# Will this change to a Trainium2 kernel pass its check?

The kernel runs 3 model parts in a row (gemma270, modernb, openelm) on the 8 cores of one Trainium2 chip. It is written with Tile and Bass and kept as a source tree under src/, which a build step joins into one file. The check builds it, runs it in the instruction-level simulator with the race detector on, and compares the outputs with a reference. The source before the change passes.

## The change

~~~diff
--- a/src/common/consts.py
+++ b/src/common/consts.py
@@ -37,20 +37,20 @@
 def where(core):
     table = core.nc.inline_tensor(row_positions(), name="row_positions")
     core.nc.gpsimd.dma_start(out=core.tile("where")[:], in_=tokens.own(core, table[:, :, :], core.pool_pid))
-def load_tables(core):
-    nc = core.nc
-    table = nc.inline_tensor(np.concatenate([rotation(), owners()], axis=1), name="tables")
+def table_load(core):
+    table = core.nc.inline_tensor(np.concatenate([rotation(), owners()], axis=1), name="tables")
+    return core.tile("tables"), [((slice(0, P),), table[:, :])]
+def unpack_tables(core):
     raw = core.tile("tables")
-    nc.scalar.dma_start(out=raw[:], in_=table[:, :])
-    nc.vector.tensor_copy(core.tile("turn")[:], raw[:, 0:P])
-    nc.vector.tensor_copy(core.tile("owner")[:], raw[:, P : P + 4])
-def gain_rows(core, name, first, rows):
-    tile = core.tile(name)
+    core.nc.vector.tensor_copy(core.tile("turn")[:], raw[:, 0:P])
+    core.nc.vector.tensor_copy(core.tile("owner")[:], raw[:, P : P + 4])
+def gain_pieces(first, rows):
+    pieces = []
     for ap, row, count, copies in rows:
         span = P // copies
         for c in range(copies):
-            core.nc.scalar.dma_start(out=tile[row - first : row - first + count, c * span : (c + 1) * span], in_=ap)
-    return tile
+            pieces.append(((slice(row - first, row - first + count), slice(c * span, (c + 1) * span)), ap))
+    return pieces
 def gain_columns(core, rows, first, last):
     n = last - first
     ps = core.arena.bank(7, [n], BF16)
--- a/src/common/stream.py
+++ b/src/common/stream.py
@@ -1,3 +1,4 @@
+from concourse import mybir
 RING = 6
 class Stream:
     def __init__(self, core):
@@ -5,16 +6,27 @@
         self.tiles = {}
         self.sems = [core.tc.alloc_semaphore(f"load{i}") for i in range(RING)]
         self.count = 0
-    def load(self, name, source, shape, parts=128):
-        core = self.core
-        t = core.arena.chunk(name, shape, parts=parts)
-        pieces = source if isinstance(source, list) else [((slice(0, parts),), source)]
+        self.held = []
+    def into(self, tile, pieces):
+        nc = self.core.nc
         sem = self.sems[self.count % RING]
         self.count += 1
-        with core.tc.tile_critical(name=f"load_{name}", done={(sem, 16 * len(pieces)): [t]}):
+        with self.core.tc.tile_critical(name=f"load{self.count}", done={(sem, 16 * len(pieces)): [tile]}):
+            if self.held:
+                nc.sync.keepalive_nop([nc.sync.lower_ap(t[:]) for t in self.held])
+                self.held = []
             for place, src in pieces:
-                core.nc.sync.dma_start(out=t[place], in_=src).then_inc(sem, 16)
+                nc.sync.dma_start(out=tile[place], in_=src).then_inc(sem, 16)
+    def load(self, name, source, shape, parts=128):
+        t = self.core.arena.chunk(name, shape, parts=parts)
+        self.into(t, source if isinstance(source, list) else [((slice(0, parts),), source)])
         self.tiles[name] = t
+    def run(self, loads):
+        with self.core.tc.manual_schedule(engines={mybir.EngineType.SP}):
+            for x in loads:
+                self.into(*x) if len(x) == 2 else self.load(*x)
+    def hold(self, *tiles):
+        self.held += tiles
     def __getitem__(self, name):
         return self.tiles[name]
 def rows_of(ap, tiles):
--- a/src/gemma270/load.py
+++ b/src/gemma270/load.py
@@ -2,13 +2,12 @@
 from src.common.arena import view
 from src.common.hw import ALU, BF16, NEG
 from src.gemma270.config import GROUPS
-def load(core):
-    nc = core.nc
-    split = lambda ap: tokens.own(core, ap.rearrange("(i r s) f -> r i (s f)", r=8, s=2))
-    nc.sync.dma_start(out=core.tile("g.x_rows")[:].rearrange("p s f -> p (s f)"), in_=split(core.ins["gemma270_x"]))
-    turn = core.tile("g.turn_rows")
-    for j, name in enumerate(("cos", "sin")):
-        nc.sync.dma_start(out=turn[:, j].rearrange("p s f -> p (s f)"), in_=split(core.ins[f"gemma270_{name}"]))
+def loads(core):
+    own = lambda name: tokens.own(core, core.ins[f"gemma270_{name}"].rearrange("(i r s) f -> r i s f", r=8, s=2))
+    rows = slice(0, 80)
+    x = core.tile("g.x_rows"), [((rows,), own("x"))]
+    turn = core.tile("g.turn_rows"), [((rows, j), own(name)) for j, name in enumerate(("cos", "sin"))]
+    return x, turn
 def x_to_columns(core):
     rows = core.tile("g.x_rows")
     for half, tiles in enumerate(((0, 1, 2), (3, 4))):
--- a/src/gemma270/output.py
+++ b/src/gemma270/output.py
@@ -1,25 +1,27 @@
 from src.common import exchange
 from src.common.arena import view
 from src.common.hw import BF16
-from src.gemma270.config import DIM_TILES
+from src.gemma270.config import DIM_TILES, GROUPS
 def finish(core, g):
     core.nc.vector.tensor_copy(core.tile("g.y")[:, :, g.cols], core.tile("g.x" + g.tag)[:])
-def send(core):
-    nc = core.nc
-    y, rows = core.tile("g.y"), core.tile("g.y_rows")
-    part = y[:].rearrange("p k (i s) -> p k s i", s=2)
+def send(core, g, banks):
+    nc, n = core.nc, g.size // 2
+    y, rows = core.tile("g.y")[:, :, g.cols], core.tile("g.y_rows" + g.tag)
+    part = y.rearrange("p k (i s) -> p k s i", s=2)
     for s in range(2):
-        ps = view(core.arena.bank(s, [640], BF16), DIM_TILES, 128)
+        ps = view(core.arena.bank(banks[s], [640], BF16), DIM_TILES, 128)
         for k in range(DIM_TILES):
-            nc.tensor.transpose(ps[0:80, k, :], part[:, k, s, :], core.tile("ident")[:])
-        nc.vector.tensor_copy(rows[:, s, :], ps[0:80].rearrange("p k f -> p (k f)"))
-    store(core, 0, rows[:].rearrange("p s f -> p (s f)"), [80, 1280])
-def store(core, index, rows, shape):
-    whole = core.nc.dram_tensor(f"gather_{index}", [8, *shape], BF16)
-    core.gathered[index] = whole
+            nc.tensor.transpose(ps[0:n, k, :], part[:, k, s, :], core.tile("ident")[:])
+        nc.vector.tensor_copy(rows[:, s, :], ps[0:n].rearrange("p k f -> p (k f)"))
+    gather(core, "y0" + g.tag, rows[:].rearrange("p s f -> p (s f)"), [n, 1280])
+def gather(core, name, rows, shape):
+    whole = core.nc.dram_tensor(f"gather_{name}", [8, *shape], BF16)
+    core.gathered[name] = whole
     with exchange.opened(core, [whole], 1) as cc:
         exchange.gather(core, cc, 0, [(whole[:, :, :], rows, "R p f -> S R p f", None)], whole)
-def store_out(core):
+def store(core):
     out = core.outs[0][:, :].rearrange("(i r s) f -> r i (s f)", r=8, s=2)
-    core.nc.scalar.dma_start(out=out, in_=core.gathered[0][:, :, :])
+    for g in GROUPS:
+        part = out[:, g.first // 2 : (g.first + g.size) // 2, :]
+        core.nc.sync.dma_start(out=part, in_=core.gathered["y0" + g.tag][:, :, :])
 
--- a/src/gemma270/plan.py
+++ b/src/gemma270/plan.py
@@ -14,10 +14,10 @@
         Buf("g.key_pos", [256], I32, "load", "load"),
         Buf("g.mask", [256], BF16, "load", "g1.attB"),
         Buf("g.y", [DIM_TILES, n], BF16, "g1.postA", "m.out"),
-        Buf("g.y_rows", [2, 640], BF16, "m.qkv", "m.out", parts=80),
     ]
     for g in GROUPS:
         b.append(Buf("g.x" + g.tag, [DIM_TILES, g.size], F32, "load", "g1.post" + g.tag))
+        b.append(Buf("g.y_rows" + g.tag, [2, 640], BF16, "g1.postA", "m.out", parts=g.size // 2))
     for i in range(LAYERS):
         for kind in ("qc", "qs", "kc", "ks"):
             b.append(Buf(f"g{i}.{kind}", [2, n], F32, f"g{i}.preA" if i == 0 else "g0.ffnA", f"g{i}.preB"))
--- a/src/modernb/load.py
+++ b/src/modernb/load.py
@@ -2,11 +2,9 @@
 from src.common.arena import view
 from src.common.hw import ALU, BF16, NEG
 from src.modernb.config import TOKENS, WINDOW
-def load(core):
-    raw = core.tile("m.turn_raw")
-    for j, name in enumerate(("cos", "sin")):
-        own = tokens.own(core, core.ins[f"modernb_{name}"].rearrange("(i r) f -> r i f", r=8), core.pool_pid)
-        core.nc.gpsimd.dma_start(out=raw[:, j, :], in_=own)
+def loads(core):
+    own = lambda name: tokens.own(core, core.ins[f"modernb_{name}"].rearrange("(i r) f -> r i f", r=8))
+    return core.tile("m.turn_raw"), [((slice(0, TOKENS), j), own(name)) for j, name in enumerate(("cos", "sin"))]
 def to_columns(core):
     turn, nc = core.tile("m.turn_rows"), core.nc
     nc.gpsimd.tensor_copy(turn[:], core.tile("m.turn_raw")[:].unsqueeze(2).to_broadcast([TOKENS, 2, 4, 32]))
--- a/src/modernb/output.py
+++ b/src/modernb/output.py
@@ -1,6 +1,6 @@
 from src.common.arena import view
 from src.common.hw import BF16
-from src.gemma270.output import store
+from src.gemma270.output import gather
 from src.modernb.config import DIM_TILES, TOKENS
 def send(core):
     nc, y, rows = core.nc, core.tile("m.y"), core.tile("m.y_rows")
@@ -8,8 +8,8 @@
     for k in range(DIM_TILES):
         nc.tensor.transpose(ps[0:TOKENS, k, :], y[:, k, :], core.tile("ident")[:])
     nc.vector.tensor_copy(rows[:], ps[0:TOKENS].rearrange("p k f -> p (k f)"))
-    store(core, 1, rows[:], [TOKENS, 768])
-def store_out(core):
+    gather(core, "y1", rows[:], [TOKENS, 768])
+def store(core):
     out = core.outs[1][:, :].rearrange("(i r) f -> r i f", r=8)
-    core.nc.scalar.dma_start(out=out, in_=core.gathered[1][:, :, :])
+    core.nc.sync.dma_start(out=out, in_=core.gathered["y1"][:, :, :])
 
--- a/src/schedule.py
+++ b/src/schedule.py
@@ -1,4 +1,3 @@
-from concourse import mybir
 from src.common import consts, core as core_module
 from src.common.arena import Arena, Buf
 from src.common.hw import BF16, F32
@@ -24,14 +23,6 @@
         Buf("eps", [8], F32, "load", "end"),
     ]
     return shared + g_plan.buffers() + m_plan.buffers() + o_plan.buffers()
-def start_loads(core):
-    with core.tc.manual_schedule(engines={mybir.EngineType.SP}):
-        for i in range(2):
-            for w in g_plan.weights(core.ins, i):
-                core.stream.load(*w)
-        keys, vals = o_plan.cache(core)
-        for w in [keys, *m_plan.weights(core.ins), vals, *o_plan.weights(core.ins)]:
-            core.stream.load(*w)
 def scale_gains(core, parts):
     g = core.tile("gains")
     for first, count, scale, shift in parts:
@@ -39,28 +30,35 @@
 def begin(core):
     core.act.want("Exp")
     consts.make(core)
-    g_load.load(core)
-    gains = consts.gain_rows(core, "gain_rows", 0, g_config.early_gains(core.ins))
+    x, turn = g_load.loads(core)
+    gains = core.tile("gain_rows")
+    for place, src in consts.gain_pieces(0, g_config.early_gains(core.ins)):
+        core.nc.scalar.dma_start(out=gains[place], in_=src)
     consts.where(core)
-    start_loads(core)
+    weights = g_plan.weights(core.ins, 0)
+    core.stream.run([x, weights[0], turn, *weights[1:4], *late_loads(core)])
     g_load.x_to_columns(core)
     consts.gain_columns(core, gains, 0, 18)
     root = 640.0**0.5
     scale_gains(core, [(g_config.G_A, 10, root, root), (g_config.G_KN, 4, 16.0, 0.0)])
     g_load.turns_to_columns(core)
-    g_load.mask(core)
+def late_loads(core):
+    rows = g_config.late_gains(core.ins) + m_config.gain_rows(core.ins) + o_config.gain_rows(core.ins)
+    return [(core.tile("gain_rows2"), consts.gain_pieces(18, rows)), m_load.loads(core), consts.table_load(core)]
 def late(core):
-    gains = consts.gain_rows(core, "gain_rows2", 18, g_config.late_gains(core.ins) + m_config.gain_rows(core.ins) + o_config.gain_rows(core.ins))
-    m_load.load(core)
-    consts.load_tables(core)
-    consts.gain_columns(core, gains, 18, 88)
+    consts.gain_columns(core, core.tile("gain_rows2"), 18, 88)
     root = 640.0**0.5
     scale_gains(core, [(g_config.G_A2, 30, root, root), (m_config.G_A, 24, 768.0**0.5, 0.0), (o_config.G_M, 12, 1536.0**0.5, 0.0), (o_config.G_KN, 1, 8.0, 0.0)])
+    consts.unpack_tables(core)
     m_load.to_columns(core)
     m_load.mask(core)
 def gemma(core):
+    keys, vals = o_plan.cache(core)
     g_qkv.tables(core, 0)
     g_qkv.qkv(core, 0, A)
+    core.stream.hold(core.tile("g0.keysA"), core.tile("g0.valsA"))
+    core.stream.run([*g_plan.weights(core.ins, 0)[4:], *g_plan.weights(core.ins, 1), keys, *m_plan.weights(core.ins)])
+    g_load.mask(core)
     g_qkv.qkv(core, 0, B)
     late(core)
     out_b = None
@@ -82,6 +80,7 @@
         out_b = g_ffn.ffn(core, i, B)
     g_project.add_normed(core, B, *out_b, g_config.G_M2 + 5)
     g_output.finish(core, B)
+    g_output.send(core, A, (4, 5))
 def run(tc, stack, ins, outs):
     arena = Arena(tc, stack, buffers(), STAGES)
     scratch = stack.enter_context(tc.sbuf_pool(name="scratch", bufs=2))
@@ -91,19 +90,21 @@
     gemma(core)
     o_cache.key_columns(core)
     m_qkv.qkv(core)
-    g_output.send(core)
-    g_output.store_out(core)
+    core.stream.hold(core.tile("m.keys"), core.tile("m.vals"))
+    core.stream.run([*o_plan.cache(core)[1:], *o_plan.weights(core.ins)])
     m_attend.attend(core)
+    g_output.send(core, B, (0, 1))
     m_project.project_out(core)
     m_ffn.ffn(core)
     o_qkv.take(core)
     o_qkv.qkv(core)
     m_output.send(core)
-    m_output.store_out(core)
     core.nc.gpsimd.memset(core.tile("o.q")[:], 0.0)
     o_qkv.place(core)
     o_attend.attend(core)
     o_project.project_out(core)
+    g_output.store(core)
+    m_output.store(core)
     o_ffn.ffn(core)
     o_output.finish(core)
 
~~~

## Review

The change moves the loads of gain_rows2, m.turn_raw and tables to the SP queue, where the weights already were, through a new run in src/common/stream.py, and adds hold. What does the arena in src/common/arena.py do for placement and reuse of chunks, and what happens when a chunk is taken?

~~~text
$ cat -n src/common/arena.py | sed -n '1,72p'
1	from src.common.hw import BANK_BYTES, BANK_F32, BF16, F32, P, width
2	SBUF_BYTES = 207 * 1024
3	SCRATCH_BYTES = 29 * 1024
4	class Buf:
5	    def __init__(self, name, shape, dtype, first, last, parts=P):
6	        self.name, self.shape, self.dtype, self.first, self.last, self.parts = name, list(shape), dtype, first, last, parts
7	        size = width(dtype)
8	        for n in shape:
9	            size *= n
10	        self.bytes = -(-size // 32) * 32
11	        self.offset = None
12	def lay_out(bufs, stages):
13	    order = {s: i for i, s in enumerate(stages)}
14	    top, done = 0, []
15	    for b in sorted(bufs, key=lambda b: -b.bytes):
16	        lo, hi = order[b.first], order[b.last]
17	        assert lo <= hi, b.name
18	        near = sorted((d for d in done if order[d.first] <= hi and order[d.last] >= lo), key=lambda d: d.offset)
19	        at = 0
20	        for d in near:
21	            if at + b.bytes <= d.offset:
22	                break
23	            at = max(at, d.offset + d.bytes)
24	        b.offset = at
25	        done.append(b)
26	        top = max(top, at + b.bytes)
27	    return top
28	class Arena:
29	    def __init__(self, tc, stack, bufs, stages):
30	        self.bufs = {b.name: b for b in bufs}
31	        assert len(self.bufs) == len(bufs)
32	        self.fixed = lay_out(bufs, stages)
33	        self.ring_bytes = (SBUF_BYTES - SCRATCH_BYTES - self.fixed) // 64 * 64
34	        print("bytes: fixed", self.fixed, "ring", self.ring_bytes)
35	        assert self.ring_bytes > 0
36	        self.sbuf = stack.enter_context(tc.sbuf_pool(name="arena", bufs=1))
37	        self.psum = stack.enter_context(tc.psum_pool(name="banks", bufs=1))
38	        self.at = 0
39	        self.count = 0
40	        self.tiles = {}
41	    def tile(self, name):
42	        if name not in self.tiles:
43	            b = self.bufs[name]
44	            self.tiles[name] = self.sbuf.tile([b.parts, *b.shape], b.dtype, name=f"a_{b.name}", tag=f"a_{b.name}", offset=b.offset)
45	        return self.tiles[name]
46	    def chunk(self, name, shape, dtype=BF16, parts=P):
47	        size = width(dtype)
48	        for n in shape:
49	            size *= n
50	        size = -(-size // 64) * 64
51	        if self.at + size > self.ring_bytes:
52	            self.at = 0
53	        at, self.at = self.at, self.at + size
54	        return self.sbuf.tile([parts, *shape], dtype, name=f"w_{name}", tag=f"w_{name}", offset=self.fixed + at)
55	    def bank(self, first, shape, dtype=F32, parts=P):
56	        size = width(dtype)
57	        for n in shape:
58	            size *= n
59	        banks = -(-size // BANK_BYTES)
60	        assert first + banks <= 8
61	        self.count += 1
62	        whole = self.psum.tile([P, banks * BANK_F32 * 4 // width(dtype)], dtype, name=f"b{first}_{self.count}", tag=f"b{first}_{self.count}", offset=first * BANK_BYTES)
63	        return whole
64	def view(tile, *dims, parts=P, start=0):
65	    n = 1
66	    for d in dims:
67	        n *= d
68	    flat = tile[0:parts, start : start + n]
69	    if len(dims) == 1:
70	        return flat
71	    names = "abcd"[: len(dims)]
72	    return flat.rearrange(f"p ({' '.join(names)}) -> p {' '.join(names)}", **dict(zip(names, dims)))
~~~

The arena places each Buf by stage range and lets disjoint stages share bytes. Which stages and which order of calls does src/schedule.py set before the change?

~~~text
$ cat -n src/schedule.py | sed -n '1,80p'
1	from concourse import mybir
2	from src.common import consts, core as core_module
3	from src.common.arena import Arena, Buf
4	from src.common.hw import BF16, F32
5	from src.common.stream import Stream
6	from src.gemma270 import attend as g_attend, config as g_config, ffn as g_ffn, load as g_load, output as g_output, plan as g_plan, project as g_project, qkv as g_qkv
7	from src.gemma270.config import A, B
8	from src.modernb import attend as m_attend, config as m_config, ffn as m_ffn, load as m_load, output as m_output, plan as m_plan, project as m_project, qkv as m_qkv
9	from src.openelm import attend as o_attend, cache as o_cache, config as o_config, ffn as o_ffn, output as o_output, plan as o_plan, project as o_project, qkv as o_qkv
10	STAGES = ["load"] + g_plan.STAGES[:2] + ["late"] + g_plan.STAGES[2:]
11	STAGES += ["o.cache", "m.qkv", "m.att", "m.out", "m.ffn", "o.qkv", "o.att", "o.out", "o.ffn", "end"]
12	def buffers():
13	    shared = [
14	        Buf("tables", [132], F32, "late", "late"),
15	        Buf("gain_rows", [128], BF16, "load", "load", parts=18),
16	        Buf("gain_rows2", [128], BF16, "late", "late", parts=70),
17	        Buf("gains", [88], F32, "load", "end"),
18	        Buf("ident", [128], BF16, "load", "end"),
19	        Buf("ones", [128], BF16, "load", "end"),
20	        Buf("head_ones", [128], BF16, "load", "end"),
21	        Buf("turn", [128], BF16, "late", "end"),
22	        Buf("owner", [4], BF16, "late", "end"),
23	        Buf("where", [2], F32, "load", "late"),
24	        Buf("eps", [8], F32, "load", "end"),
25	    ]
26	    return shared + g_plan.buffers() + m_plan.buffers() + o_plan.buffers()
27	def start_loads(core):
28	    with core.tc.manual_schedule(engines={mybir.EngineType.SP}):
29	        for i in range(2):
30	            for w in g_plan.weights(core.ins, i):
31	                core.stream.load(*w)
32	        keys, vals = o_plan.cache(core)
33	        for w in [keys, *m_plan.weights(core.ins), vals, *o_plan.weights(core.ins)]:
34	            core.stream.load(*w)
35	def scale_gains(core, parts):
36	    g = core.tile("gains")
37	    for first, count, scale, shift in parts:
38	        consts.affine(core, g[:, first : first + count], g[:, first : first + count], scale, shift)
39	def begin(core):
40	    core.act.want("Exp")
41	    consts.make(core)
42	    g_load.load(core)
43	    gains = consts.gain_rows(core, "gain_rows", 0, g_config.early_gains(core.ins))
44	    consts.where(core)
45	    start_loads(core)
46	    g_load.x_to_columns(core)
47	    consts.gain_columns(core, gains, 0, 18)
48	    root = 640.0**0.5
49	    scale_gains(core, [(g_config.G_A, 10, root, root), (g_config.G_KN, 4, 16.0, 0.0)])
50	    g_load.turns_to_columns(core)
51	    g_load.mask(core)
52	def late(core):
53	    gains = consts.gain_rows(core, "gain_rows2", 18, g_config.late_gains(core.ins) + m_config.gain_rows(core.ins) + o_config.gain_rows(core.ins))
54	    m_load.load(core)
55	    consts.load_tables(core)
56	    consts.gain_columns(core, gains, 18, 88)
57	    root = 640.0**0.5
58	    scale_gains(core, [(g_config.G_A2, 30, root, root), (m_config.G_A, 24, 768.0**0.5, 0.0), (o_config.G_M, 12, 1536.0**0.5, 0.0), (o_config.G_KN, 1, 8.0, 0.0)])
59	    m_load.to_columns(core)
60	    m_load.mask(core)
61	def gemma(core):
62	    g_qkv.tables(core, 0)
63	    g_qkv.qkv(core, 0, A)
64	    g_qkv.qkv(core, 0, B)
65	    late(core)
66	    out_b = None
67	    for i in range(2):
68	        g_attend.attend(core, i, A)
69	        g_project.project_out(core, i, A)
70	        if i:
71	            g_project.add_normed(core, B, *out_b, g_config.G_M2 + 5 * (i - 1))
72	            g_qkv.qkv(core, i, B)
73	        out_a = g_ffn.ffn(core, i, A)
74	        g_attend.attend(core, i, B)
75	        g_project.add_normed(core, A, *out_a, g_config.G_M2 + 5 * i)
76	        if i == 0:
77	            g_qkv.tables(core, 1)
78	            g_qkv.qkv(core, 1, A)
79	        else:
80	            g_output.finish(core, A)
~~~

tables and gain_rows2 are declared for late only, while the changed begin loads them. Which stage ranges do the gemma270 tiles have?

~~~text
$ cat -n src/gemma270/plan.py | sed -n '1,54p'
1	from src.common.arena import Buf
2	from src.common.hw import BF16, F32, I32
3	from src.common.stream import rows_of
4	from src.gemma270.config import DIM_TILES, GROUPS, HIDDEN_TILES, LAYERS, TOKENS
5	STAGES = ["g0.preA", "g0.preB", "g0.attA", "g0.outA", "g0.ffnA", "g0.attB", "g0.postA", "g1.preA", "g0.outB", "g0.ffnB"]
6	STAGES += ["g1.attA", "g1.outA", "g1.preB", "g1.ffnA", "g1.attB", "g1.postA", "g1.outB", "g1.ffnB", "g1.postB"]
7	def buffers():
8	    n = TOKENS
9	    b = [
10	        Buf("g.x_rows", [2, 640], BF16, "load", "load", parts=80),
11	        Buf("g.turn_rows", [2, 2, 128], BF16, "load", "load", parts=80),
12	        Buf("g.cos", [n], F32, "load", "g1.preA"),
13	        Buf("g.sin", [n], F32, "load", "g1.preA"),
14	        Buf("g.key_pos", [256], I32, "load", "load"),
15	        Buf("g.mask", [256], BF16, "load", "g1.attB"),
16	        Buf("g.y", [DIM_TILES, n], BF16, "g1.postA", "m.out"),
17	        Buf("g.y_rows", [2, 640], BF16, "m.qkv", "m.out", parts=80),
18	    ]
19	    for g in GROUPS:
20	        b.append(Buf("g.x" + g.tag, [DIM_TILES, g.size], F32, "load", "g1.post" + g.tag))
21	    for i in range(LAYERS):
22	        for kind in ("qc", "qs", "kc", "ks"):
23	            b.append(Buf(f"g{i}.{kind}", [2, n], F32, f"g{i}.preA" if i == 0 else "g0.ffnA", f"g{i}.preB"))
24	        for g in GROUPS:
25	            s, t, m = f"g{i}.", g.tag, g.size
26	            b += [
27	                Buf(s + "h" + t, [DIM_TILES, m], BF16, s + "pre" + t, s + "pre" + t),
28	                Buf(s + "k" + t, [2, m], BF16, s + "pre" + t, s + "att" + t),
29	                Buf(s + "v" + t, [256], BF16, s + "pre" + t, s + "att" + t, parts=m),
30	                Buf(s + "q" + t, [2, g.blocks, 4, 32], BF16, s + "pre" + t, s + "att" + t),
31	                Buf(s + "qsq" + t, [2, g.blocks, 4, 32], BF16, s + "pre" + t, s + "pre" + t),
32	                Buf(s + "rq" + t, [g.blocks], F32, s + "pre" + t, s + "att" + t),
33	                Buf(s + "keys" + t, [8, 2, m], BF16, s + "pre" + t, s + "attB"),
34	                Buf(s + "vals" + t, [g.key_tiles, 256], BF16, s + "pre" + t, s + "attB"),
35	                Buf(s + "mix" + t, [2, 4, m], BF16, s + "att" + t, s + "out" + t),
36	                Buf(s + "h2" + t, [DIM_TILES, m], BF16, s + "out" + t, s + "ffn" + t),
37	                Buf(s + "hid" + t, [HIDDEN_TILES, m], BF16, s + "ffn" + t, s + "ffn" + t),
38	            ]
39	    return b
40	def weights(ins, i):
41	    w = lambda name: ins[f"gemma270_{name}"][i]
42	    s = f"g{i}."
43	    loads = [
44	        (s + "w_k", rows_of(w("w_k"), 5), [5, 256]),
45	        (s + "w_v", rows_of(w("w_v"), 5), [5, 256]),
46	        (s + "w_q", rows_of(w("w_q"), 5), [5, 1024]),
47	        (s + "w_o", rows_of(w("w_o"), 8), [8, 640]),
48	    ]
49	    for c in range(4):
50	        cols = slice(512 * c, 512 * c + 512)
51	        loads.append((f"{s}w_gate{c}", rows_of(w("w_gate")[:, cols], 5), [5, 512]))
52	        loads.append((f"{s}w_up{c}", rows_of(w("w_up")[:, cols], 5), [5, 512]))
53	        loads.append((f"{s}w_down{c}", rows_of(w("w_down")[cols, :], 4), [4, 640]))
54	    return loads
~~~

g.key_pos is declared for the stage load alone, while the changed gemma makes the mask after the first qkv; g.x_rows and g.turn_rows also end with load. Which tiles and banks does the gemma270 mask touch, and what reads g.x_rows and g.turn_rows?

~~~text
$ cat -n src/gemma270/load.py | sed -n '1,33p'
1	from src.common import tokens, transpose
2	from src.common.arena import view
3	from src.common.hw import ALU, BF16, NEG
4	from src.gemma270.config import GROUPS
5	def load(core):
6	    nc = core.nc
7	    split = lambda ap: tokens.own(core, ap.rearrange("(i r s) f -> r i (s f)", r=8, s=2))
8	    nc.sync.dma_start(out=core.tile("g.x_rows")[:].rearrange("p s f -> p (s f)"), in_=split(core.ins["gemma270_x"]))
9	    turn = core.tile("g.turn_rows")
10	    for j, name in enumerate(("cos", "sin")):
11	        nc.sync.dma_start(out=turn[:, j].rearrange("p s f -> p (s f)"), in_=split(core.ins[f"gemma270_{name}"]))
12	def x_to_columns(core):
13	    rows = core.tile("g.x_rows")
14	    for half, tiles in enumerate(((0, 1, 2), (3, 4))):
15	        got = view(core.arena.bank(half, [480], BF16), 2 * len(tiles), 80)
16	        transpose.blocks(core, got, [rows[:, s, k * 128 : (k + 1) * 128] for k in tiles for s in range(2)], 80)
17	        got = got.rearrange("p (k s) i -> p k i s", s=2)
18	        for g in GROUPS:
19	            dst = core.tile("g.x" + g.tag)[:, tiles[0] : tiles[-1] + 1, :].rearrange("p k (i s) -> p k i s", s=2)
20	            src = got[:, :, g.first // 2 : (g.first + g.size) // 2, :]
21	            for s in range(2):
22	                core.nc.vector.tensor_copy(dst[:, :, :, s], src[:, :, :, s])
23	def turns_to_columns(core):
24	    turn = core.tile("g.turn_rows")
25	    for j, name in enumerate(("g.cos", "g.sin")):
26	        got = view(core.arena.bank(2 + j, [160], BF16), 2, 80)
27	        transpose.blocks(core, got, [turn[:, j, s, :] for s in range(2)], 80)
28	        core.nc.vector.tensor_copy(core.tile(name)[:].rearrange("p (i s) -> p i s", s=2), got.rearrange("p s i -> p i s"))
29	def mask(core):
30	    nc = core.nc
31	    pos, out = core.tile("g.key_pos"), core.tile("g.mask")
32	    nc.gpsimd.iota(pos[:], [[128, 2], [2, 8], [16, 8], [1, 2]], base=0, channel_multiplier=0)
33	    nc.vector.tensor_scalar(out[:], pos[:], core.tile("where")[:, 0:1], NEG, ALU.is_gt, ALU.mult)
~~~

The mask writes g.key_pos by gpsimd.iota (line 32) and reads it on the vector engine (line 33). Which sizes and stages do the modernb tiles, m.turn_raw among them, have?

~~~text
$ cat -n src/modernb/plan.py | sed -n '1,39p'
1	from src.common.arena import Buf
2	from src.common.hw import BF16, F32, I32
3	from src.common.stream import rows_of
4	from src.modernb.config import DIM_TILES, HIDDEN_TILES, TOKENS
5	def buffers():
6	    n = TOKENS
7	    return [
8	        Buf("m.turn_rows", [2, 4, 32], BF16, "late", "late", parts=n),
9	        Buf("m.turn_raw", [2, 32], BF16, "late", "late", parts=n),
10	        Buf("m.cos", [n], F32, "late", "m.qkv"),
11	        Buf("m.sin", [n], F32, "late", "m.qkv"),
12	        Buf("m.key_pos", [512], I32, "late", "late"),
13	        Buf("m.gap", [512], F32, "late", "late"),
14	        Buf("m.mask", [512], BF16, "late", "m.att"),
15	        Buf("m.x", [DIM_TILES, n], F32, "m.qkv", "m.ffn"),
16	        Buf("m.xb", [DIM_TILES, n], BF16, "m.qkv", "m.ffn"),
17	        Buf("m.h", [DIM_TILES, n], BF16, "m.qkv", "m.qkv"),
18	        Buf("m.k", [DIM_TILES, n], BF16, "m.qkv", "m.att"),
19	        Buf("m.v", [768], BF16, "m.qkv", "m.att", parts=n),
20	        Buf("m.q", [DIM_TILES, 2, n], BF16, "m.qkv", "m.att"),
21	        Buf("m.keys", [8, DIM_TILES, n], BF16, "m.qkv", "m.att"),
22	        Buf("m.vals", [4, 768], BF16, "m.qkv", "m.att"),
23	        Buf("m.mix", [DIM_TILES, n], BF16, "m.att", "m.out"),
24	        Buf("m.h2", [DIM_TILES, n], BF16, "m.out", "m.ffn"),
25	        Buf("m.hid", [HIDDEN_TILES, n], BF16, "m.ffn", "m.ffn"),
26	        Buf("m.y", [DIM_TILES, n], BF16, "m.ffn", "end"),
27	        Buf("m.y_rows", [768], BF16, "m.ffn", "end", parts=n),
28	    ]
29	def weights(ins):
30	    w = lambda name: ins[f"modernb_{name}"][:, :]
31	    return [
32	        ("m.w_k", rows_of(w("w_k"), 6), [6, 768]),
33	        ("m.w_v", rows_of(w("w_v"), 6), [6, 768]),
34	        ("m.w_q", rows_of(w("w_q"), 6), [6, 768]),
35	        ("m.w_o", rows_of(w("w_o"), 6), [6, 768]),
36	        ("m.w_gate", rows_of(w("w_gate"), 6), [6, 1152]),
37	        ("m.w_up", rows_of(w("w_up"), 6), [6, 1152]),
38	        ("m.w_down", rows_of(w("w_down"), 9), [9, 768]),
39	    ]
~~~

m.turn_raw ends with late. Which token counts and group sizes set the sizes of the gemma270 tiles?

~~~text
$ cat -n src/gemma270/config.py | sed -n '1,30p'
1	LAYERS = 2
2	DIM_TILES = 5
3	DIM = 640
4	HEADS = 4
5	HEAD = 256
6	HIDDEN_TILES = 16
7	EPS = 1e-6
8	TOKENS = 160
9	class Group:
10	    def __init__(self, tag, first, size, hidden_step, **banks):
11	        self.tag, self.first, self.size = tag, first, size
12	        self.cols = slice(first, first + size)
13	        self.blocks = size // 32
14	        self.first_block = first // 32
15	        self.key_tiles = size // 16
16	        self.hidden_step = hidden_step
17	        self.score_banks, self.turn_banks, self.mix_bank = banks["scores"], banks["turn"], banks["mix"]
18	        self.out_bank, self.sum_bank = banks["out"], banks["sums"]
19	A = Group("A", 0, 64, 4, scores=(4, 5), turn=(0, 7), mix=6, out=3, sums=3)
20	B = Group("B", 64, 96, 2, scores=(4, 5, 6, 7), turn=(0, 1), mix=2, out=2, sums=1)
21	GROUPS = (A, B)
22	HIDDEN_BANKS = (0, 1)
23	KEY_BANK, VALUE_BANK, QUERY_BANKS = 4, 5, (6, 7)
24	G_A, G_QN, G_KN, G_A2, G_M, G_M2 = 0, 10, 14, 18, 28, 38
25	def gain_row(ins, name, first, count):
26	    return ins[f"gemma270_{name}"].rearrange("l (k p) -> (l k) p", p=128), first, count, 1
27	def early_gains(ins):
28	    return [gain_row(ins, *x) for x in (("g_a", G_A, 10), ("g_kn", G_KN, 4), ("g_qn", G_QN, 4))]
29	def late_gains(ins):
30	    return [gain_row(ins, *x) for x in (("g_a2", G_A2, 10), ("g_m", G_M, 10), ("g_m2", G_M2, 10))]
~~~

Hazards: tables, gain_rows2 and m.turn_raw held early over preA tiles; g.key_pos taken late, past its declared stage; bank orders. tables, gain_rows2 and m.turn_raw are now taken in begin, ahead of the preA tiles, so the rule for shared bytes decides. Where do the docs speak of placed tiles, slots, releases and manual_schedule?

~~~text
$ grep -rnE 'offset=|manual_schedule|tile slot|slot.*(wait|free|release)|releas.*(tile|slot)|program order|priority' docs
(library or docs, not printed)
~~~

The list pointed to docs/trainium-docs/programming-models/02-tile.md, lines 48 to 65, 110 and 184 to 206, for placed tiles, scheduling and written order. For tiles that overlap, what orders the first write of one against the readers of another, and when does a build stop?

~~~text
$ cat -n docs/trainium-docs/programming-models/02-tile.md | sed -n '44,120p'
(library or docs, not printed)
~~~

Lines 48 and 110 showed that a tile's first write waits for the last use of tiles written earlier on its bytes, and that the default scheduler gives an idle engine a ready instruction by priority, most often the one traced earlier, rather than holding to the written order. Which banks and tiles hold the first qkv, and what do they need from kc and ks?

~~~text
$ cat -n src/gemma270/qkv.py | sed -n '1,57p'
1	from src.common import exchange, norms, rope
2	from src.common.arena import view
3	from src.common.hw import ACT
4	from src.common.matmul import chain, cols, project
5	from src.gemma270.config import DIM, DIM_TILES, EPS, G_A, G_KN, G_QN, HEAD, KEY_BANK, QUERY_BANKS, VALUE_BANK
6	def tables(core, i):
7	    s = f"g{i}."
8	    cos, sin = core.tile("g.cos"), core.tile("g.sin")
9	    for kind, first in (("k", G_KN), ("q", G_QN)):
10	        lo, hi = core.gain(first + 2 * i), core.gain(first + 2 * i + 1)
11	        rope.pair_tables(core, core.tile(f"{s}{kind}c"), core.tile(f"{s}{kind}s"), cos[:], sin[:], lo, hi)
12	def keys(core, i, g, h):
13	    s, n = f"g{i}.", g.size
14	    ps = view(core.arena.bank(KEY_BANK, [2 * n]), 2, n)
15	    for e in range(2):
16	        project(core, ps[:, e, :], core.stream[s + "w_k"], cols(e), h, DIM_TILES)
17	    r = norms.rms(core, core.arena.bank(g.sum_bank, [n]), ps, 2, n, HEAD, EPS)
18	    c, sn = (core.tile(f"{s}k{x}")[:, :, g.cols] for x in "cs")
19	    rope.turn_key(core, core.tile(s + "k" + g.tag), ps, c, sn, r, n)
20	def values(core, i, g, h):
21	    s, n = f"g{i}.", g.size
22	    ps = core.arena.bank(VALUE_BANK, [256])
23	    chain(core, ps[0:n, 0:256], [(h[:, d, :], core.stream[s + "w_v"][:, d, :]) for d in range(DIM_TILES)])
24	    core.nc.scalar.copy(core.tile(s + "v" + g.tag)[:], ps[0:n, 0:256])
25	def queries(core, i, g, h):
26	    s, n = f"g{i}.", g.size
27	    q, sq = core.tile(s + "q" + g.tag), core.tile(s + "qsq" + g.tag)
28	    heads = 512 // (2 * n)
29	    c, sn = (core.tile(f"{s}q{x}")[:, :, g.cols] for x in "cs")
30	    for j, first in enumerate(range(0, 4, heads)):
31	        ps = core.arena.bank(QUERY_BANKS[j], [heads * 2 * n])[:, 0 : heads * 2 * n].rearrange("p (h e n) -> p h e n", h=heads, e=2)
32	        for a in range(heads):
33	            for e in range(2):
34	                project(core, ps[:, a, e, :], core.stream[s + "w_q"], cols(2 * (first + a) + e), h, DIM_TILES)
35	        part = slice(first, first + heads)
36	        rows = lambda t, e: t[:, e, :, part, :].rearrange("p b h q -> p h b q")
37	        for e in range(2):
38	            core.nc.scalar.activation(rows(sq, e), ps[:, :, e, :].rearrange("p h (b q) -> p h b q", q=32), ACT.Square)
39	        rope.turn_queries(core, lambda e: rows(q, e), ps, c, sn, heads, n)
40	    sums = core.arena.bank(g.sum_bank, [g.blocks])
41	    for b in range(g.blocks):
42	        flat = lambda e: sq[:, e, b].rearrange("p h q -> p (h q)")
43	        chain(core, sums[:, b : b + 1], [(flat(e), core.tile("ones")[:, 0:1]) for e in range(2)])
44	    norms.rstd(core, sums[:, 0 : g.blocks], HEAD, EPS, out=core.tile(s + "rq" + g.tag))
45	def qkv(core, i, g):
46	    s, n = f"g{i}.", g.size
47	    x, h = core.tile("g.x" + g.tag), core.tile(s + "h" + g.tag)
48	    all_keys, all_vals = core.tile(s + "keys" + g.tag), core.tile(s + "vals" + g.tag)
49	    with exchange.opened(core, [all_keys, all_vals], 2) as cc:
50	        r = norms.rms(core, core.arena.bank(g.sum_bank, [n]), x[:], DIM_TILES, n, DIM, EPS)
51	        norms.scale_columns(core, h, x, lambda t: core.gain(G_A + 5 * i + t), r, DIM_TILES)
52	        keys(core, i, g, h)
53	        flat = core.tile(s + "k" + g.tag)[:].rearrange("p e n -> p (e n)")
54	        exchange.gather(core, cc, 0, [(all_keys[:].rearrange("p r e n -> p r (e n)"), flat, "R p f -> S p R f", None)], all_keys)
55	        values(core, i, g, h)
56	        exchange.gather(core, cc, 1, [(all_vals[:], core.tile(s + "v" + g.tag)[:], "R (j i) e -> S (R i) j e", dict(i=16))], all_vals)
57	        queries(core, i, g, h)
~~~

The first qkv holds banks 3, 4, 5, 6 for group A; the turning of keys alone reads kc and ks, the queries read qc and qs. Which engines and banks do consts.gain_columns and the table copy use?

~~~text
$ cat -n src/common/consts.py | sed -n '1,60p'
1	import numpy as np
2	from src.common import arena as ar
3	from src.common import tokens
4	from src.common.hw import ALU, BF16, CORES, F32, P
5	def rotation():
6	    r = np.zeros((P, P), np.float32)
7	    for m in range(P):
8	        if m % 64 < 32:
9	            r[m + 32, m] = -1.0
10	        else:
11	            r[m - 32, m] = 1.0
12	    return r
13	def owners():
14	    s = np.zeros((P, 4), np.float32)
15	    for row in range(36):
16	        s[row, row % 12 // 4] = 1.0
17	    return s
18	def row_positions():
19	    t = np.zeros((CORES, P, 2), np.float32)
20	    for r in range(CORES):
21	        for p in range(P):
22	            q = p % 32
23	            t[r, p, 0] = 16 * (q // 2) + 2 * r + q % 2
24	            t[r, p, 1] = 8 * (p % 64) + r
25	    return t
26	def make(core):
27	    nc = core.nc
28	    ident = core.tile("ident")
29	    nc.gpsimd.memset(ident[:], 1.0)
30	    nc.gpsimd.affine_select(ident[:], ident[:], [[-1, P]], ALU.is_equal, 0.0, base=0, channel_multiplier=1)
31	    nc.vector.memset(core.tile("ones")[:], 1.0)
32	    heads = core.tile("head_ones")
33	    nc.vector.memset(heads[:], 0.0)
34	    for half in range(2):
35	        cut = slice(64 * half, 64 * half + 64)
36	        nc.vector.memset(heads[cut, cut], 1.0)
37	def where(core):
38	    table = core.nc.inline_tensor(row_positions(), name="row_positions")
39	    core.nc.gpsimd.dma_start(out=core.tile("where")[:], in_=tokens.own(core, table[:, :, :], core.pool_pid))
40	def load_tables(core):
41	    nc = core.nc
42	    table = nc.inline_tensor(np.concatenate([rotation(), owners()], axis=1), name="tables")
43	    raw = core.tile("tables")
44	    nc.scalar.dma_start(out=raw[:], in_=table[:, :])
45	    nc.vector.tensor_copy(core.tile("turn")[:], raw[:, 0:P])
46	    nc.vector.tensor_copy(core.tile("owner")[:], raw[:, P : P + 4])
47	def gain_rows(core, name, first, rows):
48	    tile = core.tile(name)
49	    for ap, row, count, copies in rows:
50	        span = P // copies
51	        for c in range(copies):
52	            core.nc.scalar.dma_start(out=tile[row - first : row - first + count, c * span : (c + 1) * span], in_=ap)
53	    return tile
54	def gain_columns(core, rows, first, last):
55	    n = last - first
56	    ps = core.arena.bank(7, [n], BF16)
57	    core.nc.tensor.transpose(ps[:, 0:n], rows[0:n], core.tile("ident")[0:n, 0:n])
58	    core.nc.vector.tensor_copy(core.tile("gains")[:, first:last], ps[:, 0:n])
59	def affine(core, out, src, scale, shift):
60	    core.nc.vector.tensor_scalar(out, src, scale, shift, ALU.mult, ALU.add)
~~~

late copies tables and transposes gain_rows2 into bank 7. Which tiles do rope.pair_tables and turn_key hold while kc and ks wait, scratch included?

~~~text
$ cat -n src/common/rope.py | sed -n '1,27p'
1	from src.common.hw import ALU, F32, P
2	def pair_tables(core, c, s, cos, sin, lo, hi, scale=1.0):
3	    v = core.nc.gpsimd
4	    v.tensor_scalar(c[:, 0, :], cos, lo, scale, ALU.mult, ALU.mult)
5	    v.tensor_scalar(c[:, 1, :], cos, hi, scale, ALU.mult, ALU.mult)
6	    v.tensor_scalar(s[:, 0, :], sin, hi, -scale, ALU.mult, ALU.mult)
7	    v.tensor_scalar(s[:, 1, :], sin, lo, scale, ALU.mult, ALU.mult)
8	def turn_key(core, out, x, c, s, r, n):
9	    v = core.nc.vector
10	    a = core.tmp("work_a", [P, 2, n], F32)
11	    b = core.tmp("work_b", [P, 2, n], F32)
12	    v.tensor_tensor(a[:], x, c, ALU.mult)
13	    for e in range(2):
14	        v.tensor_tensor(b[:, e, :], x[:, 1 - e, :], s[:, e, :], ALU.mult)
15	    v.tensor_tensor(a[:], a[:], b[:], ALU.add)
16	    v.tensor_tensor(out[:], a[:], r[:].unsqueeze(1).to_broadcast([P, 2, n]), ALU.mult)
17	def turn_queries(core, rows, x, c, s, heads, n):
18	    v = core.nc.vector
19	    shape = [P, heads, n]
20	    a = core.tmp("work_a", [P, heads, 2, n], F32)
21	    b = core.tmp("work_b", [P, heads, 2, n], F32)
22	    v.tensor_tensor(a[:], x, c.unsqueeze(1).to_broadcast([P, heads, 2, n]), ALU.mult)
23	    for e in range(2):
24	        v.tensor_tensor(b[:, :, e, :], x[:, :, 1 - e, :], s[:, e, :].unsqueeze(1).to_broadcast(shape), ALU.mult)
25	    for e in range(2):
26	        split = lambda t: t[:, :, e, :].rearrange("p h (b q) -> p h b q", q=32)
27	        v.tensor_tensor(rows(e), split(a), split(b), ALU.add)
~~~

GpSimd writes kc and ks (rope lines 3 to 7). Ring of waits to weigh: m.turn_raw holds ks bytes while m.turn_rows may need kc bytes. Which engines and banks does to_columns use?

~~~text
$ cat -n src/modernb/load.py | sed -n '1,24p'
1	from src.common import tokens
2	from src.common.arena import view
3	from src.common.hw import ALU, BF16, NEG
4	from src.modernb.config import TOKENS, WINDOW
5	def load(core):
6	    raw = core.tile("m.turn_raw")
7	    for j, name in enumerate(("cos", "sin")):
8	        own = tokens.own(core, core.ins[f"modernb_{name}"].rearrange("(i r) f -> r i f", r=8), core.pool_pid)
9	        core.nc.gpsimd.dma_start(out=raw[:, j, :], in_=own)
10	def to_columns(core):
11	    turn, nc = core.tile("m.turn_rows"), core.nc
12	    nc.gpsimd.tensor_copy(turn[:], core.tile("m.turn_raw")[:].unsqueeze(2).to_broadcast([TOKENS, 2, 4, 32]))
13	    ps = view(core.arena.bank(3, [2 * TOKENS], BF16), 2, TOKENS)
14	    for j, name in enumerate(("m.cos", "m.sin")):
15	        nc.tensor.transpose(ps[:, j, :], turn[:, j].rearrange("p c f -> p (c f)"), core.tile("ident")[0:TOKENS, 0:TOKENS])
16	    for j, name in enumerate(("m.cos", "m.sin")):
17	        nc.vector.tensor_copy(core.tile(name)[:], ps[:, j, :])
18	def mask(core):
19	    nc = core.nc
20	    pos, gap, out = core.tile("m.key_pos"), core.tile("m.gap"), core.tile("m.mask")
21	    nc.gpsimd.iota(pos[:], [[128, 4], [1, 8], [8, 16]], base=0, channel_multiplier=0)
22	    nc.vector.tensor_scalar(gap[:], pos[:], core.tile("where")[:, 1:2], None, ALU.subtract)
23	    nc.vector.scalar_tensor_tensor(gap[:], gap[:], -1.0, gap[:], ALU.mult, ALU.max)
24	    nc.vector.tensor_scalar(out[:], gap[:], float(WINDOW), NEG, ALU.is_gt, ALU.mult)
~~~

to_columns copies m.turn_raw to m.turn_rows on GpSimd (line 12) and transposes into bank 3. Whether kc or m.turn_rows comes first on shared bytes decides; the slot order stays open between readiness and traced order. By the sizes read, kc (19072 to 20352), ks (20352 to 21632), tables (from 19072), m.turn_rows (from 19616), gain_rows2 (from 20128) and m.turn_raw (from 20384) share bytes. Does the build find a cycle through m.turn_raw, m.turn_rows, kc and ks?

## Verdict

1. The change writes gain_rows2, m.turn_raw and tables in begin, ahead of g_qkv.tables; their Bufs stay "late" (schedule.py 14, 16; modernb/plan.py 9). g0.kc and g0.ks end at preB (gemma270/plan.py 23), so lay_out lets them share bytes.
2. By the sizes: xA ends at 19072; kc 19072-20352, ks 20352-21632; tables 19072-19616, m.turn_rows 19616-20128, gain_rows2 20128-20384, m.turn_raw 20384-20512.
3. Before, the late loads followed both qkv calls, so they waited for kc and ks. The Tile page (line 48) makes a first write wait for the last use of tiles written earlier on its bytes.
4. Now ks waits for m.turn_raw, whose reader (modernb/load.py 12) writes m.turn_rows; that waits for kc, whose reader turn_key (rope.py 12 to 14) needs ks. This is a cycle. gain_rows2 adds one likely: its transpose uses bank 7 (consts.py 56), behind the B queries.
5. Open: if slots go by readiness alone, m.turn_rows may come before kc and the cycle vanishes; this weighs less.
6. g.key_pos (3584-4608) meets g0.valsB (3072-6144), written later, and misses keysA (6144): likely closed. Banks 4 and 5 in send and the final stores: open, lighter. The outcome is a deadlock.

Forecast: deadlock.

## The check

~~~text
tile_stack_gemma270_modernb_openelm.py: 41 modules, 1315 lines
E   concourse.bass_interp.DeadlockException: Deadlock detected!
E   Tile a_g0.kc_229 (needed by I-231, InstTensorScalarPtr from src/common/rope.py:4) is waiting for a slot of tag 'a_g0.kc' (without tag= or offset=, a tile's tag is its name) of pool 'arena' (bufs=1); live tiles on the bytes of that tag's free slots: a_gain_rows2_125.
E   Tile a_g0.ks_230 (needed by I-233, InstTensorScalarPtr from src/common/rope.py:6) is waiting for a slot of tag 'a_g0.ks' (without tag= or offset=, a tile's tag is its name) of pool 'arena' (bufs=1); live tiles on the bytes of that tag's free slots: a_gain_rows2_125, a_m.turn_raw_126.
E   Tile a_g1.ks_1331 (needed by I-1334, InstTensorScalarPtr from src/common/rope.py:6) is waiting for a slot of tag 'a_g1.ks' (without tag= or offset=, a tile's tag is its name) of pool 'arena' (bufs=1); live tiles on the bytes of that tag's free slots: a_g0.hB_564, a_g0.rqA_364, a_g0.vA_303, a_where_123.
E   Tile b4_13_586 (needed by I-587, InstMatmult from src/common/matmul.py:4) is waiting for a slot of tag 'b4_13' (without tag= or offset=, a tile's tag is its name) of pool 'banks' (bufs=1); live tiles on the bytes of that tag's free slots: b4_7_266.
E   Tile b6_16_628 (needed by I-629, InstMatmult from src/common/matmul.py:4) is waiting for a slot of tag 'b6_16' (without tag= or offset=, a tile's tag is its name) of pool 'banks' (bufs=1); live tiles on the bytes of that tag's free slots: b6_10_309.
E   Tile b7_19_699 (needed by I-700, InstMatmult from src/common/consts.py:57) is waiting for a slot of tag 'b7_19' (without tag= or offset=, a tile's tag is its name) of pool 'banks' (bufs=1); live tiles on the bytes of that tag's free slots: b7_17_658.
E   If tiles on the same bytes must be live at the same time, give one of them other bytes, for example with offset= or a larger ring window.
Core 0 deadlocked waiting for tile slot a_g0.kc_229 (space=SB, bytes=163840, tag=Some("a_g0.kc_arena_95")) in I-231
Core 0 deadlocked waiting for tile slot a_g0.kc_229 (space=SB, bytes=163840, tag=Some("a_g0.kc_arena_95")) in I-232
Core 0 deadlocked waiting for tile slot a_g0.ks_230 (space=SB, bytes=163840, tag=Some("a_g0.ks_arena_95")) in I-233
Core 0 deadlocked waiting for tile slot a_g0.ks_230 (space=SB, bytes=163840, tag=Some("a_g0.ks_arena_95")) in I-234
Core 0 deadlocked waiting for tile slot a_g1.ks_1331 (space=SB, bytes=163840, tag=Some("a_g1.ks_arena_95")) in I-1334
Core 0 deadlocked waiting for tile slot a_g1.ks_1331 (space=SB, bytes=163840, tag=Some("a_g1.ks_arena_95")) in I-1335
Core 0 deadlocked waiting for tile slot b4_13_586 (space=PSUM, bytes=262144, tag=Some("b4_13_banks_98")) in I-587
Core 0 deadlocked waiting for tile slot b6_16_628 (space=PSUM, bytes=262144, tag=Some("b6_16_banks_98")) in I-629
Core 0 deadlocked waiting for tile slot b7_19_699 (space=PSUM, bytes=262144, tag=Some("b7_19_banks_98")) in I-700
(cores stuck: [0]; every core's waits and its program are in check.log)
1 failed
~~~

## Finding the cause

The check named gain_rows2 and m.turn_raw as live on the bytes of kc and ks, with the late transpose behind bank 7; m.turn_rows is not named, so the forecast ring through it did not show. Which instructions does the log list as blocked beside those nine?

~~~text
$ grep -rnE '[Bb]locked|[Ss]tuck|waiting|turn_raw|turn_rows|a_tables|key_pos|bytes: fixed|head of' check.log
5:Core 0, ins I-290, InstTensorTensor from src/common/rope.py:12 deadlocked waiting for instruction I-231, InstTensorScalarPtr from src/common/rope.py:4 to complete in instruction I-290
6:Core 0, ins I-290, InstTensorTensor from src/common/rope.py:12 deadlocked waiting for instruction I-232, InstTensorScalarPtr from src/common/rope.py:5 to complete in instruction I-290
7:Core 0, ins I-291, InstTensorTensor from src/common/rope.py:14 deadlocked waiting for instruction I-233, InstTensorScalarPtr from src/common/rope.py:6 to complete in instruction I-291
8:Core 0, ins I-291, InstTensorTensor from src/common/rope.py:14 deadlocked waiting for instruction I-290, InstTensorTensor from src/common/rope.py:12 to start in instruction I-291
9:Core 0, ins I-292, InstTensorTensor from src/common/rope.py:14 deadlocked waiting for instruction I-234, InstTensorScalarPtr from src/common/rope.py:7 to complete in instruction I-292
10:Core 0, ins I-292, InstTensorTensor from src/common/rope.py:14 deadlocked waiting for instruction I-291, InstTensorTensor from src/common/rope.py:14 to start in instruction I-292
11:Core 0, ins I-292, InstTensorTensor from src/common/rope.py:14 deadlocked waiting for instruction I-290, InstTensorTensor from src/common/rope.py:12 to start in instruction I-292
12:Core 0, ins I-293, InstTensorTensor from src/common/rope.py:15 deadlocked waiting for instruction I-291, InstTensorTensor from src/common/rope.py:14 to complete in instruction I-293
13:Core 0, ins I-293, InstTensorTensor from src/common/rope.py:15 deadlocked waiting for instruction I-290, InstTensorTensor from src/common/rope.py:12 to complete in instruction I-293
14:Core 0, ins I-293, InstTensorTensor from src/common/rope.py:15 deadlocked waiting for instruction I-292, InstTensorTensor from src/common/rope.py:14 to complete in instruction I-293
15:Core 0, ins I-294, InstTensorTensor from src/common/rope.py:16 deadlocked waiting for instruction I-293, InstTensorTensor from src/common/rope.py:15 to complete in instruction I-294
16:Core 0, ins I-295, InstRemoteDMABroadcastHostgenTriggerAnt from src/common/exchange.py:10 deadlocked waiting for instruction I-294, InstTensorTensor from src/common/rope.py:16 to complete in instruction I-295
17:Core 0, ins I-296, InstRemoteWaitInc from src/common/exchange.py:11 deadlocked waiting for instruction I-295, InstRemoteDMABroadcastHostgenTriggerAnt from src/common/exchange.py:10 to complete in instruction I-296
18:Core 0, ins I-305, InstRemoteDMABroadcastHostgenTriggerAnt from src/common/exchange.py:10 deadlocked waiting for instruction I-296, InstRemoteWaitInc from src/common/exchange.py:11 to start in instruction I-305
19:Core 0, ins I-306, InstRemoteWaitInc from src/common/exchange.py:11 deadlocked waiting for instruction I-305, InstRemoteDMABroadcastHostgenTriggerAnt from src/common/exchange.py:10 to complete in instruction I-306
[cut]
~~~

The log lists the key turn at rope.py 12 to 16, the queries behind its start, and a drain (I-4351) in the held section at stream.py 14. What does the log say of the late copies at modernb/load.py and consts.py, and does a warning name drains?

~~~text
$ grep -rnE 'from src/(modernb/load|common/consts|gemma270/load|schedule)\.py:[0-9]+ deadlocked|[Ww]arn|done=' check.log
1:WARNING: tile_critical section (traced at src/common/stream.py:14) still waits and drains, because done= leaves out a_g0.keysA_242, a_g0.valsA_243
2:WARNING: tile_critical section (traced at src/common/stream.py:14) still waits and drains, because done= leaves out a_m.keys_3027, a_m.vals_3028
683:Core 0, ins I-701, InstTensorCopy from src/common/consts.py:58 deadlocked waiting for instruction I-700, InstMatmult from src/common/consts.py:57 to complete in instruction I-701
684:Core 0, ins I-702, InstTensorScalarPtr from src/common/consts.py:60 deadlocked waiting for instruction I-701, InstTensorCopy from src/common/consts.py:58 to complete in instruction I-702
685:Core 0, ins I-703, InstTensorScalarPtr from src/common/consts.py:60 deadlocked waiting for instruction I-701, InstTensorCopy from src/common/consts.py:58 to complete in instruction I-703
686:Core 0, ins I-704, InstTensorScalarPtr from src/common/consts.py:60 deadlocked waiting for instruction I-701, InstTensorCopy from src/common/consts.py:58 to complete in instruction I-704
687:Core 0, ins I-705, InstTensorScalarPtr from src/common/consts.py:60 deadlocked waiting for instruction I-701, InstTensorCopy from src/common/consts.py:58 to complete in instruction I-705
688:Core 0, ins I-711, InstTensorCopy from src/modernb/load.py:10 deadlocked waiting for instruction I-231, InstTensorScalarPtr from src/common/rope.py:4 to start in instruction I-711
689:Core 0, ins I-713, InstMatmult from src/modernb/load.py:13 deadlocked waiting for instruction I-711, InstTensorCopy from src/modernb/load.py:10 to complete in instruction I-713
690:Core 0, ins I-714, InstMatmult from src/modernb/load.py:13 deadlocked waiting for instruction I-711, InstTensorCopy from src/modernb/load.py:10 to complete in instruction I-714
691:Core 0, ins I-714, InstMatmult from src/modernb/load.py:13 deadlocked waiting for instruction I-713, InstMatmult from src/modernb/load.py:13 to start in instruction I-714
692:Core 0, ins I-716, InstTensorCopy from src/modernb/load.py:15 deadlocked waiting for instruction I-713, InstMatmult from src/modernb/load.py:13 to complete in instruction I-716
693:Core 0, ins I-716, InstTensorCopy from src/modernb/load.py:15 deadlocked waiting for instruction I-714, InstMatmult from src/modernb/load.py:13 to complete in instruction I-716
694:Core 0, ins I-718, InstTensorCopy from src/modernb/load.py:15 deadlocked waiting for instruction I-714, InstMatmult from src/modernb/load.py:13 to complete in instruction I-718
695:Core 0, ins I-718, InstTensorCopy from src/modernb/load.py:15 deadlocked waiting for instruction I-716, InstTensorCopy from src/modernb/load.py:15 to start in instruction I-718
696:Core 0, ins I-722, InstIota from src/modernb/load.py:19 deadlocked waiting for instruction I-649, InstActivation from src/gemma270/qkv.py:38 to start in instruction I-722
[cut]
~~~

The log showed the copy at line 10 of the changed modernb/load.py waiting for kc's first write to start, and that write waiting behind gain_rows2, whose transpose waits for bank 7. It also warns of drains where done= leaves out held tiles. Does the check get past the build once the three early tiles are laid out from load?

The message names g0.kc waiting on the bytes of gain_rows2, g0.ks on those of gain_rows2 and m.turn_raw, and the late transpose (consts.py 57) waiting for bank 7 behind b7_17, likely the B queries' second bank. A second ring: ks waits for m.turn_raw, whose copy (I-711) waits for kc's write (I-231). The change of the loads in begin set this off.

~~~diff
--- a/src/modernb/plan.py
+++ b/src/modernb/plan.py
@@ -6,7 +6,7 @@
     n = TOKENS
     return [
         Buf("m.turn_rows", [2, 4, 32], BF16, "late", "late", parts=n),
-        Buf("m.turn_raw", [2, 32], BF16, "late", "late", parts=n),
+        Buf("m.turn_raw", [2, 32], BF16, "load", "late", parts=n),
         Buf("m.cos", [n], F32, "late", "m.qkv"),
         Buf("m.sin", [n], F32, "late", "m.qkv"),
         Buf("m.key_pos", [512], I32, "late", "late"),
--- a/src/schedule.py
+++ b/src/schedule.py
@@ -10,9 +10,9 @@
 STAGES += ["o.cache", "m.qkv", "m.att", "m.out", "m.ffn", "o.qkv", "o.att", "o.out", "o.ffn", "end"]
 def buffers():
     shared = [
-        Buf("tables", [132], F32, "late", "late"),
+        Buf("tables", [132], F32, "load", "late"),
         Buf("gain_rows", [128], BF16, "load", "load", parts=18),
-        Buf("gain_rows2", [128], BF16, "late", "late", parts=70),
+        Buf("gain_rows2", [128], BF16, "load", "late", parts=70),
         Buf("gains", [88], F32, "load", "end"),
         Buf("ident", [128], BF16, "load", "end"),
         Buf("ones", [128], BF16, "load", "end"),
~~~

The build should get past the scheduler: kc and ks no longer share bytes with the three early tiles, so both rings should open. The outputs likely match and the check passes; the warnings on drains at stream.py 14 remain, and they are the part most likely to bring another failure.

~~~text
tile_stack_gemma270_modernb_openelm.py: 41 modules, 1315 lines
Relative error of output 0 in the simulator: 5.320e-03
Relative error of output 1 in the simulator: 6.143e-03
Relative error of output 2 in the simulator: 6.526e-03
1 passed
~~~

The fix was run again with one part left out at a time (lines of the changed kernel):
- src/modernb/plan.py:9: needed; without it: E   concourse.bass_interp.DeadlockException: Deadlock detected!
- src/schedule.py:13: not needed, the check passes without it.
- src/schedule.py:15: needed; without it: E   concourse.bass_interp.DeadlockException: Deadlock detected!

What is left of the fix, which passes:

~~~diff
--- a/src/modernb/plan.py
+++ b/src/modernb/plan.py
@@ -6,7 +6,7 @@
     n = TOKENS
     return [
         Buf("m.turn_rows", [2, 4, 32], BF16, "late", "late", parts=n),
-        Buf("m.turn_raw", [2, 32], BF16, "late", "late", parts=n),
+        Buf("m.turn_raw", [2, 32], BF16, "load", "late", parts=n),
         Buf("m.cos", [n], F32, "late", "m.qkv"),
         Buf("m.sin", [n], F32, "late", "m.qkv"),
         Buf("m.key_pos", [512], I32, "late", "late"),
--- a/src/schedule.py
+++ b/src/schedule.py
@@ -12,7 +12,7 @@
     shared = [
         Buf("tables", [132], F32, "late", "late"),
         Buf("gain_rows", [128], BF16, "load", "load", parts=18),
-        Buf("gain_rows2", [128], BF16, "late", "late", parts=70),
+        Buf("gain_rows2", [128], BF16, "load", "late", parts=70),
         Buf("gains", [88], F32, "load", "end"),
         Buf("ident", [128], BF16, "load", "end"),
         Buf("ones", [128], BF16, "load", "end"),
~~~

## Why

The change writes gain_rows2 and m.turn_raw in begin, ahead of g_qkv.tables, while their Bufs still start at "late", so gain_rows2 shares bytes with g0.kc and g0.ks, and m.turn_raw with g0.ks. Tile's scheduler stopped the build: g0.kc (I-231) waited for gain_rows2, whose transpose (consts.py 57) waited for bank 7 behind b7_17, likely the B queries'; the queries waited behind turn_key (I-290, I-291), which waited for kc and ks; g0.ks also waited for m.turn_raw, whose copy (I-711) waited for I-231 to start. Starting both Bufs at "load" passed; leaving out either edit gave a deadlock, whose waits are not printed.

In these runs, gain_rows2 and m.turn_raw passed when written in late with ranges from "late" or in begin with ranges from "load", and failed in begin with one or both ranges from "late".

Read before the verdict: src/common/arena.py:1-72, src/schedule.py:1-80, src/gemma270/plan.py:1-54, src/gemma270/load.py:1-33, src/modernb/plan.py:1-39, src/gemma270/config.py:1-30, docs/trainium-docs/programming-models/02-tile.md:44-120, src/gemma270/qkv.py:1-57, src/common/consts.py:1-60, src/common/rope.py:1-27, src/modernb/load.py:1-24.
